# Will this change to a Trainium2 kernel pass its check?

The kernel runs 4 model parts in a row (lintf, samvit, mingru, tinystar) on the 8 cores of one Trainium2 chip. It is written with Tile and Bass and kept as a source tree under src/, which a build step joins into one file. The check builds it, runs it in the instruction-level simulator with the race detector on, and compares the outputs with a reference. The source before the change passes.

## The change

~~~diff
--- a/src/common/acts.py
+++ b/src/common/acts.py
@@ -1,11 +1,12 @@
 from concourse import mybir
+from src.common.tables import act
 ALU = mybir.AluOpType
 ACT = mybir.ActivationFunctionType
 def elu_plus_one(env, out, ps, tmp):
     nc = env.nc
     nc.vector.tensor_scalar(tmp, ps, 0.0, None, ALU.min)
-    nc.scalar.activation(tmp, tmp, ACT.Exp)
+    act(env, tmp, tmp, ACT.Exp)
     nc.vector.scalar_tensor_tensor(out, ps, 0.0, tmp, ALU.max, ALU.add)
 def half_tanh(env, out, x, bias):
-    env.nc.scalar.activation(out, x, ACT.Tanh, bias=bias, scale=0.5)
+    act(env, out, x, ACT.Tanh, bias=bias, scale=0.5)
 
--- a/src/common/mlp.py
+++ b/src/common/mlp.py
@@ -1,10 +1,12 @@
 from concourse import mybir
 from src.common.arena import F32
 from src.common.matmuls import chain, tile_bias
+from src.common.tables import act, switch
 GELU = mybir.ActivationFunctionType.Gelu_apprx_tanh
 BANK = 512
 def up_gelu(env, hid, rhs, w, bias, kt, lane="ring"):
     _, tiles, n = hid.shape
+    switch(env, "gelu")
     per = min(BANK // n, tiles)
     for g in range(0, tiles, per):
         hi = min(g + per, tiles)
@@ -12,5 +14,6 @@
         tile_bias(env, ps[:], bias, (g, hi))
         for m in range(g, hi):
             chain(env, ps[:, m - g, :], [(w[:, k, m * 128 : (m + 1) * 128], rhs(k)) for k in range(kt)], first=False, last=m == hi - 1)
-        env.nc.scalar.activation(hid[:, g:hi, :], ps[:], GELU)
+        act(env, hid[:, g:hi, :], ps[:], GELU)
+    switch(env, "exp")
 
--- a/src/common/norms.py
+++ b/src/common/norms.py
@@ -1,11 +1,12 @@
 from concourse import mybir
 from src.common.arena import F32
 from src.common.matmuls import chain
+from src.common.tables import act
 ALU = mybir.AluOpType
 ACT = mybir.ActivationFunctionType
 def rstd(env, out, v, count, eps):
-    env.nc.scalar.activation(out, v, ACT.Ln, bias=env.consts[eps][: v.shape[0]], scale=1.0 / count)
-    env.nc.scalar.activation(out, out, ACT.Exp, scale=-0.5)
+    act(env, out, v, ACT.Ln, bias=env.consts[eps][: v.shape[0]], scale=1.0 / count)
+    act(env, out, out, ACT.Exp, scale=-0.5)
 def rows(env, out, x, eps, tag):
     nc = env.nc
     stats, mv = env[f"{tag}.stats"], env[f"{tag}.mv"]
--- a/src/common/outputs.py
+++ b/src/common/outputs.py
@@ -1,3 +1,4 @@
+from concourse import mybir
 from src.common.arena import Slot
 from src.common.transposes import to_rows
 CORES = 8
@@ -10,8 +11,6 @@
     def slots(self, start, first, last):
         shape = (self.per * self.n, self.blocks, self.width)
         return [Slot(f"{self.name}.rows", (self.n, self.width), first, last), Slot(self.landing, shape, start, last)]
-    def clear(self, env, engine):
-        engine.memset(env[self.landing][:], 0.0)
     def send(self, env, y, out):
         rows, every, n, per = env[f"{self.name}.rows"], env[self.landing], self.n, self.per
         env.nc.any.tensor_copy(rows[:].rearrange("n (k p) -> n k p", p=128), to_rows(env, y)[:])
@@ -19,7 +18,8 @@
             lo = n * (rank % per)
             return [(0, every[lo : lo + n, rank // per, :], rows[:])]
         env.exchange.route(every[:], sends)
-        for b in range(self.blocks):
-            cores = min(per, CORES - b * per)
-            env.nc.sync.dma_start(out[b * per * n : (b * per + cores) * n, :], every[0 : cores * n, b, :])
+        for arm in env.tc.SwitchCoreId([mybir.EngineType.SP], n=256):
+            for b in range(self.blocks if arm.logical % CORES == 0 else 0):
+                cores = min(per, CORES - b * per)
+                env.nc.sync.dma_start(out[b * per * n : (b * per + cores) * n, :], every[0 : cores * n, b, :])
 
--- /dev/null
+++ b/src/common/stream.py
@@ -0,0 +1,30 @@
+from concourse import mybir
+RING = 2
+DEPTH = 2
+class Stream:
+    def __init__(self, tc, nc):
+        self.tc, self.nc = tc, nc
+        self.sems = [tc.alloc_semaphore(f"stream{i}") for i in range(RING)]
+        self.count, self.gate = 0, []
+    def hold(self, *insts):
+        self.gate += insts
+    def load(self, tile, pieces):
+        sem = self.sems[self.count % RING]
+        self.count += 1
+        first = None
+        with self.tc.tile_critical(name=f"load{self.count}", done={(sem, 16 * len(pieces)): [tile]}):
+            for i, (dst, src) in enumerate(pieces):
+                if i >= DEPTH:
+                    self.nc.sync.wait_ge(sem, 16 * (i - DEPTH + 1))
+                dma = self.nc.sync.dma_start(dst, src)
+                dma.then_inc(sem, 16)
+                first = first or dma
+        info = mybir.DependencyInfo(mybir.DependencyClass.Sync, mybir.DependencyReason.DATA)
+        for inst in self.gate:
+            self.tc.add_manual_dep(first.ins, inst.ins.name, info, reason="the exchange goes first")
+        self.gate = []
+    def matrix(self, env, name, src, step=1):
+        tile, view = env[name], src.rearrange("(k p) n -> p k n", p=128)
+        k = view.shape[1]
+        self.load(tile, [(tile[:, i : min(i + step, k), :], view[:, i : min(i + step, k), :]) for i in range(0, k, step)])
+
--- /dev/null
+++ b/src/common/tables.py
@@ -0,0 +1,15 @@
+from concourse import mybir
+ACT = mybir.ActivationFunctionType
+SETS = {"exp": "natural_log_exp_and_others", "gelu": "gelu_apprx_tanh_and_others"}
+def switch(env, name):
+    load = lambda: env.nc.scalar.preload_act_table_set(SETS[name])
+    last = env.kept.get("act")
+    if last is None:
+        load()
+    else:
+        with env.tc.issue_after(last.ins):
+            load()
+def act(env, *args, **kw):
+    inst = env.kept["act"] = env.nc.scalar.activation(*args, **kw)
+    return inst
+
--- a/src/lintf/load.py
+++ b/src/lintf/load.py
@@ -1,14 +1,17 @@
 from concourse import bass
-from src.common.loads import as_row, bias_rows, k_tiles
+from src.common.loads import as_row, bias_rows
 from src.lintf.config import D, N, VEC
 def load(env):
-    nc, ins, x = env.nc, env.ins, env["lintf.x"]
+    nc, ins, x, stream = env.nc, env.ins, env["lintf.x"], env.stream
     for half, start in enumerate((512, 0)):
         nc.sync.dma_start(x[half * N : (half + 1) * N, :], ins["lintf_x"][bass.ds(env.pid * N + start, N), :])
     VEC.load(env, nc.scalar)
     for i, b in enumerate("kv"):
         nc.scalar.dma_start(env["lintf.kv_bias"][:, i * D : (i + 1) * D], as_row(ins[f"lintf_b_{b}"]))
-    bias_rows(env, "lintf", nc.scalar, ("b_q", "b_o", "b_mup", "b_mdown"))
-    for w in ("w_k", "w_v", "w_q", "w_o", "w_mup", "w_mdown"):
-        nc.sync.dma_start(env[f"lintf.{w}"][:], k_tiles(ins[f"lintf_{w}"]))
+    bias_rows(env, "lintf", nc.gpsimd, ("b_q", "b_o", "b_mup", "b_mdown"))
+    for w, step in (("w_k", 4), ("w_v", 4), ("w_q", 4), ("w_o", 4)):
+        stream.matrix(env, f"lintf.{w}", ins[f"lintf_{w}"], step)
+def load_mlp(env):
+    for w, step in (("w_mup", 1), ("w_mdown", 4)):
+        env.stream.matrix(env, f"lintf.{w}", env.ins[f"lintf_{w}"], step)
 
--- a/src/main.py
+++ b/src/main.py
@@ -1,8 +1,10 @@
 from contextlib import ExitStack
 from src import schedule
+from src.common import tables
 from src.common.arena import Arena
 from src.common.env import Env
 from src.common.exchange import Exchange
+from src.common.stream import Stream
 def input_shard_spec():
     return dict(schedule.SHARDS)
 def tile_stack_lintf_samvit_mingru_tinystar_kernel(tc, ins, outs):
@@ -12,8 +14,8 @@
     with ExitStack() as stack:
         arena = Arena(tc, stack, schedule.slots(), schedule.STAGES)
         env = Env(tc, nc, ins, outs, arena, pid=nc.partition_id())
-        for i, out in enumerate(schedule.OUTPUTS):
-            out.clear(env, nc.gpsimd if i % 2 else nc.vector)
+        tables.switch(env, "exp")
+        env.stream = Stream(tc, nc)
         env.exchange = Exchange(tc, stack, [arena[name] for name in schedule.LANDINGS], schedule.EXCHANGES)
         schedule.run(env)
 
--- a/src/mingru/load.py
+++ b/src/mingru/load.py
@@ -1,12 +1,12 @@
-from src.common.loads import bias_rows, k_tiles
+from src.common.loads import bias_rows
 from src.mingru.config import VEC
 def load_small(env):
-    VEC.load(env, env.nc.sync)
-    bias_rows(env, "mingru", env.nc.sync, ("b_o",))
+    VEC.load(env, env.nc.gpsimd)
+    bias_rows(env, "mingru", env.nc.gpsimd, ("b_o",))
 def load_gates(env):
     for w in ("w_f", "w_u", "w_y"):
-        env.nc.sync.dma_start(env[f"mingru.{w}"][:], k_tiles(env.ins[f"mingru_{w}"]))
+        env.stream.matrix(env, f"mingru.{w}", env.ins[f"mingru_{w}"], 4)
 def load_weights(env):
-    for w in ("w_o", "w_mgate", "w_mup", "w_mdown"):
-        env.nc.sync.dma_start(env[f"mingru.{w}"][:], k_tiles(env.ins[f"mingru_{w}"]))
+    for w, step in (("w_o", 4), ("w_mgate", 1), ("w_mup", 1), ("w_mdown", 4)):
+        env.stream.matrix(env, f"mingru.{w}", env.ins[f"mingru_{w}"], step)
 
--- a/src/mingru/mlp.py
+++ b/src/mingru/mlp.py
@@ -2,6 +2,7 @@
 from src.common.acts import half_tanh
 from src.common.arena import F32
 from src.common.matmuls import chain, columns_out
+from src.common.tables import switch
 from src.mingru.config import HT, KT, N
 ALU = mybir.AluOpType
 def mlp(env):
@@ -14,6 +15,7 @@
         banks.append(ps)
     gate, up = banks
     half_tanh(env, act[:], gate[:], 0.0)
+    switch(env, "exp")
     nc.vector.scalar_tensor_tensor(act[:], act[:], 1.0, gate[:], ALU.add, ALU.mult)
     nc.vector.scalar_tensor_tensor(hid[:], act[:], 0.5, up[:], ALU.mult, ALU.mult)
     ps = env.arena.bank([128, KT, N], F32, "psO")
--- a/src/mingru/norm.py
+++ b/src/mingru/norm.py
@@ -1,5 +1,6 @@
 from src.common import norms
-from src.mingru.config import BLOCKS, D, EPS, KT, N, SENT, VEC
+from src.common.tables import switch
+from src.mingru.config import D, EPS, KT, N, SENT, VEC
 def overlaps(rank, size, to_size, start=0):
     for to in range(8):
         lo, hi = start + to * to_size, start + (to + 1) * to_size
@@ -9,9 +10,11 @@
 def share(env):
     y, hT, h, yr, xr = env["samvit.y"], env["mingru.hT"], env["mingru.h"], env["mingru.yr"], env["mingru.xr"]
     norms.rms_norm(env, hT, y[:, 0:KT, :], VEC(env, "mingru_g_a"), D, EPS, "mingru.n")
-    env.exchange.route(h[:], lambda rank: [(to, h[:, rank], hT[:]) for to in (4, 5, 6, 7, 0, 1, 2, 3)] if rank < BLOCKS else [], split=True)
+    switch(env, "gelu")
+    env.exchange.gather(h[:], hT[:].rearrange("p k r -> p (k r)"), "R p f -> S p R f")
     env.nc.gpsimd.tensor_copy(yr[:].rearrange("p n k -> p k n"), y[:, 0:KT, :])
     env.exchange.route(xr[:], lambda rank: [(to, xr[:, b : b + n, :], yr[:, a : a + n, :]) for to, a, b, n in overlaps(rank, SENT, N)])
 def norm_mid(env):
     norms.rms_norm(env, env["mingru.hT"][:, :, 0:N], env["mingru.x1"][:], VEC(env, "mingru_g_m"), D, EPS, "mingru.n")
+    switch(env, "gelu")
 
--- a/src/mingru/plan.py
+++ b/src/mingru/plan.py
@@ -1,6 +1,6 @@
 from src.common.arena import F32, Slot
 from src.common.norms import scratch
-from src.mingru.config import BLOCKS, CH, D, HID, HT, KT, N, OUT, SENT, TIME, VEC
+from src.mingru.config import CH, D, HID, HT, KT, N, OUT, SENT, TIME, VEC
 def slots():
     a, scan, end = "lintf.load", "mingru.scan", "mingru.mlp"
     out = VEC.slots(a, end) + OUT.slots(a, end, "tinystar.qkv") + scratch("mingru.n", KT, SENT, "mingru.norm", end, Slot)
@@ -14,7 +14,7 @@
         Slot("mingru.b_o", (KT, 128), a, "mingru.project"),
         Slot("mingru.f_bias", (128, 1), a, scan, F32),
         Slot("mingru.hT", (128, KT, SENT), "mingru.norm", end),
-        Slot("mingru.h", (128, BLOCKS, KT, SENT), a, scan),
+        Slot("mingru.h", (128, 8, KT * SENT), a, scan),
         Slot("mingru.yr", (128, SENT, KT), "mingru.norm", scan),
         Slot("mingru.xr", (128, N, KT), a, "mingru.project"),
         Slot("mingru.prod", (CH, 8, N), scan, scan),
--- a/src/mingru/scan.py
+++ b/src/mingru/scan.py
@@ -2,13 +2,14 @@
 from src.common.acts import half_tanh
 from src.common.arena import F32
 from src.common.matmuls import chain
-from src.mingru.config import BLOCKS, CH, KT, TIME, VEC
+from src.common.tables import switch
+from src.mingru.config import BLOCKS, CH, KT, SENT, TIME, VEC
 ALU = mybir.AluOpType
 def project_in(env, name):
     h, w = env["mingru.h"], env[f"mingru.w_{name}"]
     ps = env.arena.bank([CH, TIME], F32, "psG")
     out = ps[:].rearrange("p (b t) -> p b t", b=BLOCKS)
-    chain(env, out, [(w[:, k, :], h[:, :, k, :]) for k in range(KT)])
+    chain(env, out, [(w[:, k, :], h[:, 0:BLOCKS, k * SENT : (k + 1) * SENT]) for k in range(KT)])
     return ps
 def constants(env):
     env.nc.vector.tensor_scalar(env["mingru.f_bias"][:], VEC(env, "mingru_b_f"), 1.5, 0.5, ALU.add, ALU.mult)
@@ -22,6 +23,7 @@
     nc.vector.scalar_tensor_tensor(feed[:], u[:], VEC(env, "mingru_b_u"), drop[:], ALU.add, ALU.mult)
     nc.vector.tensor_tensor_scan(trail[:], keep[:], feed[:], 0.0, ALU.mult, ALU.add)
     half_tanh(env, side[:], y[:], 0.0)
+    switch(env, "exp")
     nc.vector.scalar_tensor_tensor(side[:], side[:], 1.0, y[:], ALU.add, ALU.mult)
     nc.vector.scalar_tensor_tensor(prod[:].rearrange("p s r -> p (s r)"), side[:], 0.5, trail[:], ALU.mult, ALU.mult)
     env.exchange.scatter(env["mingru.trails"][:], prod[:], "R p S f -> S p R f")
--- a/src/mingru/stages.py
+++ b/src/mingru/stages.py
@@ -1,17 +1,16 @@
 from src.mingru.config import OUT, VEC
-from src.mingru.load import load_gates, load_small
 from src.mingru.mlp import mlp
 from src.mingru.norm import norm_mid, share
 from src.mingru.project import project
 from src.mingru.scan import constants, scan
-def prepare(env):
-    load_small(env)
+def first_norm(env):
     VEC.turn(env)
     constants(env)
+    share(env)
 def second_part(env):
     norm_mid(env)
     mlp(env)
 def send(env):
     OUT.send(env, env["mingru.y"], env.outs[2])
-STEPS = [("mingru.norm", share), ("mingru.scan", scan), ("mingru.project", project), ("mingru.mlp", second_part)]
+STEPS = [("mingru.norm", first_norm), ("mingru.scan", scan), ("mingru.project", project), ("mingru.mlp", second_part)]
 
--- a/src/samvit/attend.py
+++ b/src/samvit/attend.py
@@ -1,6 +1,7 @@
 from concourse import mybir
 from src.common.arena import BF16, F32
 from src.common.matmuls import chain
+from src.common.tables import act
 from src.samvit.config import HEADS, MT, N, WIN
 ALU = mybir.AluOpType
 ACT = mybir.ActivationFunctionType
@@ -24,7 +25,7 @@
         nc.vector.tensor_scalar(top[:, HEADS + a : HEADS + a + MT], top[:, a : a + MT], -0.125, None, ALU.mult)
         for m in range(MT):
             i = HEADS + a + m
-            nc.scalar.activation(p[:, a + m, :], ps[:, m, :], ACT.Exp, bias=top[:, i : i + 1], scale=0.125)
+            act(env, p[:, a + m, :], ps[:, m, :], ACT.Exp, bias=top[:, i : i + 1], scale=0.125)
         turned = env.arena.bank([WIN, MT, WIN], BF16, "psP")
         for m in range(MT):
             nc.tensor.transpose(turned[:, m, :], p[:, a + m, :], env.consts["ident"][:])
--- a/src/samvit/load.py
+++ b/src/samvit/load.py
@@ -6,22 +6,22 @@
     return bass.AP(pos.tensor, pos.offset + start, [[1, N], [pos.shape[1], HEADS], [1, N]])
 def load_small(env):
     nc, ins, pos = env.nc, env.ins, env["samvit.pos"]
-    VEC.load(env, nc.sync)
-    nc.sync.dma_start(env["samvit.v_bias"][:], as_row(ins["samvit_b_v"]))
-    bias_rows(env, "samvit", nc.sync, ("b_q", "b_k", "b_o", "b_up", "b_down"))
+    VEC.load(env, nc.gpsimd)
+    nc.gpsimd.dma_start(env["samvit.v_bias"][:], as_row(ins["samvit_b_v"]))
+    bias_rows(env, "samvit", nc.gpsimd, ("b_q", "b_k", "b_o", "b_up", "b_down"))
     src, odd = ins["samvit_pos_bias"], env.pid % 2
     same = (src.shape[1] - 1) // 2 - (N - 1)
     for q, k, start in ((0, 0, same), (1, 1, same), (0, 1, same + N - odd * (2 * N)), (1, 0, same - N + odd * (2 * N))):
-        nc.sync.dma_start(pos[q * N : (q + 1) * N, :, k, :], hankel(src, start))
+        nc.gpsimd.dma_start(pos[q * N : (q + 1) * N, :, k, :], hankel(src, start))
 def load_weights(env):
-    nc, ins, w_o, odd = env.nc, env.ins, env["samvit.w_o"], env.pid % 2
+    ins, w_o, odd, stream = env.ins, env["samvit.w_o"], env.pid % 2, env.stream
     for w in ("w_q", "w_k", "w_v"):
-        nc.sync.dma_start(env[f"samvit.{w}"][:], k_tiles(ins[f"samvit_{w}"]))
-    for part, start in ((0, odd * COLS), (1, COLS - odd * COLS)):
-        nc.sync.dma_start(w_o[:, part * MT : (part + 1) * MT, :], k_tiles(ins["samvit_w_o"][bass.ds(start, COLS), :]))
-    nc.sync.dma_start(env["samvit.w_up"][:], k_tiles(ins["samvit_w_up"]))
+        stream.matrix(env, f"samvit.{w}", ins[f"samvit_{w}"], 6)
+    parts = [(w_o[:, i * MT : (i + 1) * MT, :], k_tiles(ins["samvit_w_o"][bass.ds(start, COLS), :])) for i, start in enumerate((odd * COLS, COLS - odd * COLS))]
+    stream.load(w_o, parts)
+    stream.matrix(env, "samvit.w_up", ins["samvit_w_up"])
 def load_last(env):
-    env.nc.sync.dma_start(env["samvit.w_down"][:], k_tiles(env.ins["samvit_w_down"]))
+    env.stream.matrix(env, "samvit.w_down", env.ins["samvit_w_down"], 4)
 def constants(env):
     nc, flip, ones = env.nc, env["samvit.flip"], env.consts["ones"]
     nc.vector.memset(flip[:], 0.0)
--- a/src/samvit/stages.py
+++ b/src/samvit/stages.py
@@ -1,16 +1,16 @@
 from src.samvit.attend import attend
 from src.samvit.config import OUT, VEC
-from src.samvit.load import constants, load_small
+from src.samvit.load import constants
 from src.samvit.mlp import mlp
 from src.samvit.norm import norm_in, norm_mid
 from src.samvit.project import project, swap
 from src.samvit.qkv import qkv
-def prepare(env):
-    load_small(env)
+def first_norm(env):
     VEC.turn(env)
+    norm_in(env, env["lintf.y0"][:])
+def heads(env):
     constants(env)
-def first_norm(env):
-    norm_in(env, env["lintf.y0"][:])
+    qkv(env)
 def output(env):
     swap(env)
     project(env, env["lintf.y0"])
@@ -19,6 +19,6 @@
     mlp(env)
 def send(env):
     OUT.send(env, env["samvit.y"], env.outs[1])
-STEPS = [("samvit.norm", first_norm), ("samvit.qkv", qkv), ("samvit.attend", attend), ("samvit.project", output)]
+STEPS = [("samvit.norm", first_norm), ("samvit.qkv", heads), ("samvit.attend", attend), ("samvit.project", output)]
 LAST = [("samvit.mlp", second_part)]
 
--- a/src/schedule.py
+++ b/src/schedule.py
@@ -1,5 +1,6 @@
 from src.common import consts
 from src.lintf import config as lintf
+from src.lintf import load as lintf_load
 from src.lintf import plan as lintf_plan
 from src.lintf import stages as lintf_stages
 from src.mingru import config as mingru
@@ -19,8 +20,10 @@
 STAGES = [name for name, _ in STEPS]
 AHEAD = {
     "lintf.load": [consts.build],
-    "lintf.norm": [samvit_stages.prepare, mingru_stages.prepare, tinystar_stages.prepare, samvit_load.load_weights, mingru_load.load_gates],
-    "samvit.norm": [samvit_load.load_last],
+    "lintf.kv": [samvit_load.load_small],
+    "lintf.q": [lintf_load.load_mlp],
+    "lintf.mlp": [samvit_load.load_weights, mingru_load.load_small, tinystar_load.load_small],
+    "samvit.norm": [samvit_load.load_last, mingru_load.load_gates],
     "samvit.mlp": [mingru_load.load_weights],
     "mingru.norm": [lintf_stages.send, tinystar_load.load_weights],
     "mingru.project": [samvit_stages.send, tinystar_cache.prepare],
@@ -28,7 +31,6 @@
 }
 SHARDS = lintf.SHARDS | samvit.SHARDS | mingru.SHARDS | tinystar.SHARDS
 LANDINGS = lintf_plan.LANDINGS + samvit_plan.LANDINGS + mingru_plan.LANDINGS + tinystar_plan.LANDINGS
-OUTPUTS = lintf.OUT + [samvit.OUT, mingru.OUT, tinystar.OUT]
 EXCHANGES = 14
 def slots():
     layers = lintf_plan.slots() + samvit_plan.slots() + mingru_plan.slots() + tinystar_plan.slots()
--- a/src/tinystar/attend.py
+++ b/src/tinystar/attend.py
@@ -1,6 +1,7 @@
 from concourse import mybir
 from src.common.arena import BF16, F32
 from src.common.matmuls import chain
+from src.common.tables import act
 from src.tinystar.config import BLOCKS, GROUP, HEADS, KEYS, N, RUN
 ALU = mybir.AluOpType
 ACT = mybir.ActivationFunctionType
@@ -15,7 +16,7 @@
     p, col = env[f"tinystar.p{g}"], top[:n, 4 * g : 4 * g + 4]
     nc.vector.tensor_reduce(col[:, 0:1], ps[:, 0:KEYS], mybir.AxisListType.X, ALU.max)
     nc.vector.tensor_scalar(col[:, 1:2], col[:, 0:1], -0.125, None, ALU.mult)
-    nc.scalar.activation(p[:, 0:KEYS], ps[:, 0:KEYS], ACT.Exp, bias=col[:, 1:2], scale=0.125, accum_out=col[:, 2:3])
+    act(env, p[:, 0:KEYS], ps[:, 0:KEYS], ACT.Exp, bias=col[:, 1:2], scale=0.125, accum_out=col[:, 2:3])
     nc.vector.reciprocal(col[:, 3:4], col[:, 2:3])
     nc.vector.tensor_scalar(p[:, 0:KEYS], p[:, 0:KEYS], col[:, 3:4], None, ALU.mult)
     return p
--- a/src/tinystar/cache.py
+++ b/src/tinystar/cache.py
@@ -19,6 +19,7 @@
         nc.gpsimd.tensor_copy(wq2[:, :, :, s, :], env["tinystar.w_q"][:].rearrange("p k (h e) -> p k h e", h=HEADS))
         nc.gpsimd.tensor_copy(wk2[:, :, s, :], env["tinystar.w_k"][:])
 def prepare(env):
+    env.nc.gpsimd.memset(env["tinystar.q"][:], 0.0)
     pair_keys(env)
     turn_keys(env)
     twice(env)
--- a/src/tinystar/load.py
+++ b/src/tinystar/load.py
@@ -1,19 +1,20 @@
-from src.common.loads import as_row, as_rows, bias_rows, k_tiles
+from src.common.loads import as_row, as_rows, bias_rows
 from src.tinystar.config import E, RUN, VEC
 def load_small(env):
     nc, ins = env.nc, env.ins
-    VEC.load(env, nc.sync)
-    nc.sync.dma_start(env["tinystar.v_bias"][:], as_row(ins["tinystar_b_v"]))
+    VEC.load(env, nc.gpsimd)
+    nc.gpsimd.dma_start(env["tinystar.v_bias"][:], as_row(ins["tinystar_b_v"]))
     for s in range(2):
-        nc.sync.dma_start(env["tinystar.bq2"][:, s, :], as_rows(ins["tinystar_b_q"], E))
-        nc.sync.dma_start(env["tinystar.bk2"][:, s, :], as_rows(ins["tinystar_b_k"], E))
-    bias_rows(env, "tinystar", nc.sync, ("b_o", "b_up", "b_down"))
+        nc.gpsimd.dma_start(env["tinystar.bq2"][:, s, :], as_rows(ins["tinystar_b_q"], E))
+        nc.gpsimd.dma_start(env["tinystar.bk2"][:, s, :], as_rows(ins["tinystar_b_k"], E))
+    bias_rows(env, "tinystar", nc.gpsimd, ("b_o", "b_up", "b_down"))
 def past(cache):
     return cache.rearrange("b o (p j) e -> p (b o) j e", p=RUN)
 def load_weights(env):
-    nc, ins = env.nc, env.ins
-    nc.sync.dma_start(env["tinystar.k"][:], past(ins["tinystar_k_past"]))
-    nc.sync.dma_start(env["tinystar.v"][:], past(ins["tinystar_v_past"]))
-    for w in ("w_q", "w_k", "w_v", "w_o", "w_up", "w_down"):
-        nc.sync.dma_start(env[f"tinystar.{w}"][:], k_tiles(ins[f"tinystar_{w}"]))
+    ins, stream = env.ins, env.stream
+    for c in "kv":
+        tile, view = env[f"tinystar.{c}"], past(ins[f"tinystar_{c}_past"])
+        stream.load(tile, [(tile[:, i : i + 6], view[:, i : i + 6]) for i in (0, 6)])
+    for w, step in (("w_q", 3), ("w_k", 6), ("w_v", 6), ("w_o", 3), ("w_up", 6), ("w_down", 3)):
+        stream.matrix(env, f"tinystar.{w}", ins[f"tinystar_{w}"], step)
 
--- a/src/tinystar/stages.py
+++ b/src/tinystar/stages.py
@@ -1,19 +1,17 @@
 from src.tinystar.attend import attend
 from src.tinystar.config import OUT, VEC
-from src.tinystar.load import load_small
 from src.tinystar.mlp import mlp, total
 from src.tinystar.norm import norm_in, norm_mid
 from src.tinystar.project import project
 from src.tinystar.qkv import qkv
-def prepare(env):
-    load_small(env)
+def first_norm(env):
     VEC.turn(env)
-    env.nc.gpsimd.memset(env["tinystar.q"][:], 0.0)
+    norm_in(env)
 def second_part(env):
     norm_mid(env)
     mlp(env)
 def finish(env):
     total(env)
     OUT.send(env, env["tinystar.y"], env.outs[3])
-STEPS = [("tinystar.norm", norm_in), ("tinystar.qkv", qkv), ("tinystar.attend", attend), ("tinystar.project", project), ("tinystar.mlp", second_part), ("tinystar.total", finish)]
+STEPS = [("tinystar.norm", first_norm), ("tinystar.qkv", qkv), ("tinystar.attend", attend), ("tinystar.project", project), ("tinystar.mlp", second_part), ("tinystar.total", finish)]
 
~~~

## Review

The change adds a Stream with two semaphores and activation-table preloads. Hazards: stream semaphores reused every second load, waits with two pieces in flight, the widened mingru.h, gather targets, later loads, and table sets. Which pages in docs/ describe tile_critical with done?

~~~text
$ grep -rnE 'tile_critical|done=|issue_after|preload_act_table' docs
(library or docs, not printed)
~~~

The search pointed to docs/trainium-docs/programming-models/02-tile.md, where lines 118 to 177 describe critical sections and done, and to 03-scalar-engine.md at line 162 on functions absent from a table set. What do the tile page's lines require of the values, waits and shared semaphores in a section?

~~~text
$ cat -n docs/trainium-docs/programming-models/02-tile.md | sed -n '116,180p'
(library or docs, not printed)
~~~

The page lines allow sections to share a listed semaphore, with counts taken from entry and whole tiles listed, but leave order inside a body to the kernel. The open point is a wait of 16 while two DMAs are in flight. Which lines in docs/ speak of races on semaphores, of several DMAs in flight on one semaphore, and of a wait below their total?

~~~text
$ grep -rnE 'race.detector|races? .*semaphore|semaphore.* rac(e|y)|in flight on (one|the same) semaphore|same semaphore|several DMAs|intermediate (value|count)' docs
(library or docs, not printed)
~~~

The search pointed to docs/trainium-docs/engines/05-dma-engines.md at line 152, which warns of two DMAs in flight on one semaphore where an intermediate count can pass before the earlier one has landed. Do the lines around it say whether the simulator or race detector reports such a wait?

~~~text
$ cat -n docs/trainium-docs/engines/05-dma-engines.md | sed -n '146,162p'
(library or docs, not printed)
~~~

Those lines confirm that a wait below the total can pass before the first of two DMAs is complete, but do not show whether the simulator reports it. Do lib/concourse sources or stubs name a race kind for semaphores?

~~~text
$ grep -rnE '[Ss]emaphore ?[Rr]ace|[Ss]em[Rr]ace|class \w*Race\w*|race_detect|AmbiguousWait|[Uu]norderedIncrement|[Rr]acy (wait|sem)' lib/concourse
(library or docs, not printed)
~~~

The search pointed to lib/concourse/race_detector.pyi, where SemaphoreRace is declared at line 42. Whether two DMAs pending on one counted wait are rejected is still open. Which kernels in lib/concourse wait on a multiple of 16?

~~~text
$ grep -rnE 'wait_ge\([^)]*16 \*|wait_ge\([^)]*\* 16|[Uu]nsafe.*(wait|semaphore)|semaphore.*(concurrent|outstanding|unordered)' lib/concourse
(library or docs, not printed)
~~~

Two pending pieces under a partial count remain a likely semaphore race. Another hazard is the later loads: a load before its slot's first stage could share bytes with a slot still in use. Which first stages do the samvit slots carry?

~~~text
$ cat -n src/samvit/plan.py | sed -n '1,38p'
1	from src.common.arena import F32, Slot
2	from src.common.norms import scratch
3	from src.samvit.config import COLS, D, E, HEADS, HID, HT, KT, MT, N, OUT, VEC, WIN
4	def slots():
5	    a, att, end = "lintf.load", "samvit.attend", "samvit.mlp"
6	    out = VEC.slots(a, end) + OUT.slots(a, "samvit.mlp", "mingru.mlp") + scratch("samvit.n", KT, N, "samvit.norm", end, Slot)
7	    out += [Slot(f"samvit.w_{w}", (128, KT, COLS), a, "samvit.qkv") for w in "qkv"]
8	    out += [
9	        Slot("samvit.w_o", (128, KT, D), a, "samvit.project"),
10	        Slot("samvit.w_up", (128, KT, HID), a, end),
11	        Slot("samvit.w_down", (128, HT, D), "samvit.norm", end),
12	        Slot("samvit.v_bias", (1, COLS), a, "samvit.qkv"),
13	        Slot("samvit.b_q", (MT, 128), a, "samvit.qkv"),
14	        Slot("samvit.b_k", (MT, 128), a, "samvit.qkv"),
15	        Slot("samvit.b_o", (KT, 128), a, "samvit.project"),
16	        Slot("samvit.b_up", (HT, 128), a, end),
17	        Slot("samvit.b_down", (KT, 128), a, end),
18	        Slot("samvit.pos", (128, HEADS, 2, N), a, att),
19	        Slot("samvit.flip", (128, 128), a, att),
20	        Slot("samvit.ho", (128, KT, N), "samvit.norm", "samvit.qkv"),
21	        Slot("samvit.hp", (128, KT, N), a, "samvit.qkv"),
22	        Slot("samvit.qT", (128, MT, WIN), "samvit.qkv", att),
23	        Slot("samvit.kT", (128, MT, WIN), "samvit.qkv", att),
24	        Slot("samvit.v", (WIN, HEADS, E), "samvit.qkv", att),
25	        Slot("samvit.top", (WIN, 2 * HEADS), att, att, F32),
26	        Slot("samvit.p", (WIN, HEADS, WIN), att, att),
27	        Slot("samvit.pT", (WIN, HEADS, WIN), att, att),
28	        Slot("samvit.den", (128, MT, WIN), att, att, F32),
29	        Slot("samvit.half", (128, 2, MT, N), att, "samvit.project"),
30	        Slot("samvit.mixP", (128, MT, N), a, "samvit.project"),
31	        Slot("samvit.xb", (128, KT, N), "samvit.project", end),
32	        Slot("samvit.x1", (128, KT, N), "samvit.project", end, F32),
33	        Slot("samvit.h2", (128, KT, N), end, end),
34	        Slot("samvit.hid", (128, HT, N), end, end),
35	        Slot("samvit.y", (128, KT, N), end, "mingru.project"),
36	    ]
37	    return out
38	LANDINGS = ["samvit.hp", "samvit.mixP", OUT.landing]
~~~

The order of lintf stages decides whether lintf.kv, lintf.q and lintf.mlp lie after the first stage of the slots loaded there. Which steps and slot stages does lintf set, and where?

~~~text
$ grep -rnE 'STEPS|BESIDE|Slot\(|LANDINGS|OUT =|OUT\b|, D, |D =|DEP|KT =' src/lintf
src/lintf/stages.py:1:from src.lintf.config import OUT, VEC
src/lintf/stages.py:27:    OUT[0].send(env, env["lintf.y0"], y0[512:1024, :])
src/lintf/stages.py:28:    OUT[1].send(env, env["lintf.y1"], y0[0:512, :])
src/lintf/stages.py:29:STEPS = [("lintf.load", prepare), ("lintf.norm", norm_rows), ("lintf.kv", parts), ("lintf.q", first_query), ("lintf.mix", attention), ("lintf.mlp", second_part)]
src/lintf/stages.py:30:BESIDE = [("lintf.rest", rest)]
src/lintf/norm.py:17:    t = norms.layer_norm(env, env["lintf.x1"][:], env["lintf.xb"][:], D, EPS, "lintf.n", lane)
src/lintf/config.py:4:ROWS, N, D, HEADS, E, HID = 128, 64, 512, 8, 64, 2048
src/lintf/config.py:9:OUT = [Output(f"lintf.o{half}", N, D) for half in range(2)]
src/lintf/plan.py:3:from src.lintf.config import D, E, HEADS, HID, HT, KT, N, OUT, PAIRS, ROWS, VEC
src/lintf/plan.py:7:    out += [s for o in OUT for s in o.slots(a, "lintf.rest", "samvit.mlp")]
src/lintf/plan.py:9:        Slot("lintf.x", (ROWS, D), a, end),
src/lintf/plan.py:10:        Slot("lintf.w_k", (128, KT, D), a, kv),
src/lintf/plan.py:11:        Slot("lintf.w_v", (128, KT, D), a, kv),
src/lintf/plan.py:12:        Slot("lintf.w_q", (128, KT, D), a, end),
src/lintf/plan.py:13:        Slot("lintf.w_o", (128, KT, D), a, end),
src/lintf/plan.py:14:        Slot("lintf.w_mup", (128, KT, HID), a, end),
src/lintf/plan.py:15:        Slot("lintf.w_mdown", (128, HT, D), a, end),
src/lintf/plan.py:16:        Slot("lintf.kv_bias", (1, 2 * D), a, kv),
src/lintf/plan.py:17:        Slot("lintf.b_q", (KT, 128), a, end),
src/lintf/plan.py:18:        Slot("lintf.b_o", (KT, 128), a, end),
src/lintf/plan.py:19:        Slot("lintf.b_mup", (HT, 128), a, end),
src/lintf/plan.py:20:        Slot("lintf.b_mdown", (KT, 128), a, end),
src/lintf/plan.py:21:        Slot("lintf.r.stats", (ROWS, 6), "lintf.norm", "lintf.norm", F32),
src/lintf/plan.py:22:        Slot("lintf.r.mv", (ROWS, 4), "lintf.norm", "lintf.norm", F32),
src/lintf/plan.py:23:        Slot("lintf.xhat", (ROWS, D), "lintf.norm", "lintf.norm"),
src/lintf/plan.py:24:        Slot("lintf.hT", (128, KT, ROWS), "lintf.norm", end),
src/lintf/plan.py:25:        Slot("lintf.tmp", (ROWS, D), kv, end, F32),
src/lintf/plan.py:26:        Slot("lintf.k", (ROWS, D), kv, kv),
src/lintf/plan.py:27:        Slot("lintf.v", (ROWS, HEADS, E + 1), kv, kv),
src/lintf/plan.py:28:        Slot("lintf.part", (128, PAIRS, E + 1), kv, kv),
src/lintf/plan.py:29:        Slot("lintf.parts", (128, 8, PAIRS * (E + 1)), a, "lintf.mix"),
src/lintf/plan.py:30:        Slot("lintf.sbd", (128, PAIRS, 128), a, end),
src/lintf/plan.py:31:        Slot("lintf.kbd", (128, PAIRS, 128), a, end),
src/lintf/plan.py:32:        Slot("lintf.qT", (128, KT, N), "lintf.q", end),
src/lintf/plan.py:33:        Slot("lintf.den", (128, KT, N), "lintf.mix", end, F32),
src/lintf/plan.py:34:        Slot("lintf.mixT", (128, KT, N), "lintf.mix", end),
src/lintf/plan.py:35:        Slot("lintf.xb", (128, KT, N), "lintf.mix", end),
src/lintf/plan.py:36:        Slot("lintf.x1", (128, KT, N), "lintf.mix", end, F32),
src/lintf/plan.py:37:        Slot("lintf.h2", (128, KT, N), "lintf.mlp", end),
src/lintf/plan.py:38:        Slot("lintf.hid", (128, HT, N), "lintf.mlp", end),
(43 lines in all)
~~~

The samvit slots loaded at lintf.kv and lintf.mlp and the lintf weights start at lintf.load; w_down starts at samvit.norm, the stage that loads it. No load precedes its slot there. Which lines of 05-dma-engines.md on DMA queues or semaphores say whether transfers of one queue are ordered?

~~~text
$ grep -rnE '(same|one) (DMA )?(queue|ring)|in.order|FIFO|SemaphoreRace|each other'"'"'s increments|monotonic' docs/trainium-docs/engines/05-dma-engines.md
(library or docs, not printed)
~~~

Lines 425 and 427 of 05-dma-engines.md say that sharing a queue does not prove that an earlier DMA's writes are done when a later one completes, and that the full increment of its semaphore does prove that a DMA's data is there. The piece count decides whether the wait in Stream.load is reached, since it is reached at the third piece and later. Which KT values do the configs give? The first exchange in src/mingru/norm.py became a gather. Where else does src/ call gather or route, with which pattern, and what are BLOCKS and SENT for mingru?

~~~text
$ grep -rnE 'exchange\.(gather|route|scatter)|BLOCKS.* = |SENT.* = |TIME.* = |COLS.* = |HID.* = |KT.* = |MT.* = ' src
src/tinystar/norm.py:7:    env.exchange.route(x[:], lambda rank: [(to, x[:, b : b + n, :], yr[:, a : a + n, :]) for to, a, b, n in overlaps(rank, SENT, N, FIRST)])
src/tinystar/norm.py:15:    env.exchange.gather(env["tinystar.h2"][:], h[:].rearrange("p k r -> p (k r)"), "R p f -> S p R f")
src/tinystar/config.py:6:SEQS, FIRST, SENT = 96, 224, 40
src/tinystar/config.py:7:HID = 3072 // 8
src/tinystar/config.py:8:KT, HT = D // 128, HID // 128
src/tinystar/config.py:9:RUN, BLOCKS = 88, 8
src/tinystar/mlp.py:16:    env.exchange.scatter(env["tinystar.parts"][:], part[:].rearrange("p s m j -> p s (m j)"), "R p S f -> S p R f")
src/samvit/norm.py:7:    env.exchange.route(other[:], lambda rank: [(rank ^ 1, other[:], own[:])])
src/samvit/config.py:4:N, WIN, D, DIN, HEADS, E, HID = 64, 128, 768, 512, 6, 64, 3072
src/samvit/config.py:5:COLS = HEADS * E
src/samvit/config.py:6:KT, HT, MT = D // 128, HID // 128, COLS // 128
src/samvit/project.py:6:    env.exchange.route(other[:], lambda rank: [(rank ^ 1, other[:], half[:, 1])])
src/common/outputs.py:21:        env.exchange.route(every[:], sends)
src/mingru/norm.py:12:    env.exchange.route(h[:], lambda rank: [(to, h[:, rank], hT[:]) for to in (4, 5, 6, 7, 0, 1, 2, 3)] if rank < BLOCKS else [], split=True)
src/mingru/norm.py:14:    env.exchange.route(xr[:], lambda rank: [(to, xr[:, b : b + n, :], yr[:, a : a + n, :]) for to, a, b, n in overlaps(rank, SENT, N)])
src/mingru/config.py:5:SENT, BLOCKS = 64, 5
src/mingru/config.py:6:TIME, D, CH, N, HID = 320, 512, 128, 40, 1536
src/mingru/config.py:7:KT, HT = D // 128, HID // 128
src/mingru/scan.py:27:    env.exchange.scatter(env["mingru.trails"][:], prod[:], "R p S f -> S p R f")
src/lintf/config.py:4:ROWS, N, D, HEADS, E, HID = 128, 64, 512, 8, 64, 2048
src/lintf/config.py:5:KT, HT = D // 128, HID // 128
src/lintf/state.py:19:    env.exchange.gather(landed[:], part[:].rearrange("p a b -> p (a b)"), "R p f -> S p R f")
~~~

A further hazard is a table load placed by issue_after while a later activation is not ordered behind it. The earlier search pointed to 03-scalar-engine.md at line 162 on functions that the loaded table set lacks. Does the compiler repair the set before each activation, or are wrong values left?

~~~text
$ cat -n docs/trainium-docs/engines/03-scalar-engine.md | sed -n '150,172p'
(library or docs, not printed)
~~~

Line 162 of 03-scalar-engine.md showed that the Tile path normally inserts the needed table loads, and src/mingru/config.py showed BLOCKS 5 and SENT 64. The name expected from the check is the semaphore race, from two pending pieces.

## Verdict

1. The change replaces plain weight loads, which Tile waited for, with Stream.load sections: their pieces share one semaphore, and two semaphores alternate between sections.
2. Between sections the order holds: 02-tile.md line 157 makes an increment of a listed semaphore, unless it comes from another core (line 174), wait for the previous section's count. Readers wait for 16 times the piece count.
3. Between the instructions of a section's body Tile adds no waits (line 118). samvit.w_up has step 1 and KT = 768 // 128 = 6 pieces. With DEPTH = 2, the wait before piece 2 is 16, while pieces 0 and 1, worth 16 each, are both in flight. Either one, or parts of both, can meet it. Lines 152 and 427 of 05-dma-engines.md say that such a count does not prove the earlier transfer complete and that sharing a queue does not replace a completion wait. This weighs most: likely a semaphore race. No line that was read states the detector's rule, so this stays open.
4. Table sets: line 162 of 03-scalar-engine.md has the Tile path insert the needed loads, so values are likely right.
5. mingru.h grows from 5 to 8 blocks, 3 * 4 * 64 * 2 = 1536 bytes more per partition; scan reads 0:BLOCKS. The gather pattern matches src/lintf/state.py line 19.
6. The samvit loads come no earlier than their slots' first stages in src/samvit/plan.py.

Forecast: semaphore race.

## The check

~~~text
tile_stack_lintf_samvit_mingru_tinystar.py: 51 modules, 1251 lines
E   concourse.bass_interp.WorkerRaceCondition: Worker process crashed during simulation: 1 (exit code 1), 2 (exit code 1), 3 (exit code 1), 4 (exit code 1), 5 (exit code 1), 6 (exit code 1), 7 (exit code 1), 8 (exit code 1)
E   Worker 1 raised bass_rust.SemaphoreRace: SP (I-264) waits for semaphore $101 stream0 >= 48, which can be met by SP (I-261) (incremented it to 48) and also by SP (I-262) (incremented it to 64): on hardware the wait may pass after either.
E   (The other workers' errors are in this exception's `raised`, and on stderr.)
1 failed
~~~

## Finding the cause

The check answered semaphore race, so the hazard in step 3 of the verdict fired; the output arms are not decided by that run. Does one semaphore per piece in flight, keeping DEPTH at 2, clear the report?

The message names an SP wait on stream0 for 48 that I-261 (raising it to 48) and I-262 (raising it to 64) can each meet. In src/common/stream.py, Stream.load puts every piece of a section on one semaphore, and with DEPTH = 2 the line self.nc.sync.wait_ge(sem, 16 * (i - DEPTH + 1)) runs with two pieces in flight. The counts match lintf.w_mup: w_k and w_q, one piece each (KT 512 // 128 = 4, step 4), bring stream0 to 16 + 16 = 32. w_mup has step 1, so 4 pieces; before piece 2 the wait is 32 + 16 = 48, while piece 0 and piece 1 are both pending. The new file's shared semaphore and that wait set it off. The try gives each piece in flight a semaphore of its own.

~~~diff
--- a/src/common/stream.py
+++ b/src/common/stream.py
@@ -4,18 +4,20 @@
 class Stream:
     def __init__(self, tc, nc):
         self.tc, self.nc = tc, nc
-        self.sems = [tc.alloc_semaphore(f"stream{i}") for i in range(RING)]
+        self.sems = [[tc.alloc_semaphore(f"stream{i}_{j}") for j in range(DEPTH)] for i in range(RING)]
         self.count, self.gate = 0, []
     def hold(self, *insts):
         self.gate += insts
     def load(self, tile, pieces):
-        sem = self.sems[self.count % RING]
+        sems = self.sems[self.count % RING][: len(pieces)]
+        done = {(sem, 16 * len(pieces[j::DEPTH])): [tile] for j, sem in enumerate(sems)}
         self.count += 1
         first = None
-        with self.tc.tile_critical(name=f"load{self.count}", done={(sem, 16 * len(pieces)): [tile]}):
+        with self.tc.tile_critical(name=f"load{self.count}", done=done):
             for i, (dst, src) in enumerate(pieces):
+                sem = sems[i % DEPTH]
                 if i >= DEPTH:
-                    self.nc.sync.wait_ge(sem, 16 * (i - DEPTH + 1))
+                    self.nc.sync.wait_ge(sem, 16 * (i // DEPTH))
                 dma = self.nc.sync.dma_start(dst, src)
                 dma.then_inc(sem, 16)
                 first = first or dma
~~~

Likely the check passes: each wait then counts one pending piece on its own semaphore, two pieces stay in flight, and a tile of two or more pieces is finished when both counts are full. The smaller risk is a fault elsewhere in the change that the early stop hid.

~~~text
tile_stack_lintf_samvit_mingru_tinystar.py: 51 modules, 1253 lines
Relative error of output 0 in the simulator: 2.850e-03
Relative error of output 1 in the simulator: 3.874e-03
Relative error of output 2 in the simulator: 4.891e-03
Relative error of output 3 in the simulator: 5.451e-03
1 passed
~~~

The fix was run again with one part left out at a time (lines of the changed kernel):
- src/common/stream.py:7: needed; without it: E   TypeError: 'bass_rust.SemaphoreHandle' object is not subscriptable
- src/common/stream.py:12: needed; without it: E   NameError: name 'done' is not defined
- src/common/stream.py:15: needed; without it: E   UnboundLocalError: cannot access local variable 'sem' where it is not associated with a value
- src/common/stream.py:17: needed; without it: E   NameError: name 'sem' is not defined
- src/common/stream.py:18: needed; without it: E   concourse.bass_interp.DeadlockException: Deadlock detected!

## Why

In src/common/stream.py, Stream.load put all pieces of a section on one semaphore and, with DEPTH = 2, waited for part of the count while two pieces were pending. The check raised SemaphoreRace: SP's wait for stream0 >= 48 could be met by I-261, which raised it to 48, or by I-262, which raised it to 64. The message names no tile; by the order of the loads the counts fit lintf.w_mup, after lintf.w_k and lintf.w_q brought stream0 to 32. With a semaphore per pending piece and wait counts to match, the check passed; the runs do not isolate the two, since each part left out alone gave a Python error or a deadlock. In these runs, a partial-count wait failed where either of two pending DMAs could meet it, and held where one pending DMA could.

Read before the verdict: docs/trainium-docs/programming-models/02-tile.md:116-180, docs/trainium-docs/engines/05-dma-engines.md:146-162, src/samvit/plan.py:1-38, docs/trainium-docs/engines/03-scalar-engine.md:150-172.
